# Will this change to a Trainium2 kernel pass its check?

The kernel runs 4 model parts in a row (lintf, samvit, mingru, tinystar) on the 8 cores of one Trainium2 chip. It is written with Tile and Bass and kept as a source tree under src/, which a build step joins into one file. The check builds it, runs it in the instruction-level simulator with the race detector on, and compares the outputs with a reference. The source before the change passes.

## The change

~~~diff
--- a/src/common/act.py
+++ b/src/common/act.py
@@ -4,8 +4,10 @@
     nc.vector.tensor_scalar(out=low, in0=z, scalar1=0.0, scalar2=None, op0=ALU.min)
     nc.scalar.activation(out=up, in_=low, func=ACT.Exp)
     nc.vector.scalar_tensor_tensor(out=out, in0=z, scalar=0.0, in1=up, op0=ALU.max, op1=ALU.add)
-def twice_silu(env, out, z, turn):
-    nc = env.nc
-    nc.scalar.activation(out=turn, in_=z, func=ACT.Tanh, scale=0.5)
-    nc.vector.scalar_tensor_tensor(out=out, in0=turn, scalar=1.0, in1=z, op0=ALU.add, op1=ALU.mult)
+def gelu(env, out, z):
+    return env.nc.scalar.activation(out=out, in_=z, func=ACT.Gelu_apprx_tanh)
+def half_tanh(env, out, z):
+    return env.nc.scalar.activation(out=out, in_=z, func=ACT.Tanh, scale=0.5)
+def twice_silu_of(env, out, z, turn):
+    return env.nc.vector.scalar_tensor_tensor(out=out, in0=turn, scalar=1.0, in1=z, op0=ALU.add, op1=ALU.mult)
 
--- a/src/common/env.py
+++ b/src/common/env.py
@@ -10,6 +10,7 @@
     const: Any = None
     ex: Any = None
     stream: Any = None
+    pipeline: Any = None
     shared: Any = None
     vectors_used: int = 0
     split: Any = None
--- a/src/common/mm.py
+++ b/src/common/mm.py
@@ -1,10 +1,9 @@
 from src.common.types import ALU
 def contract(env, out, steps, opened=False, last=True):
-    done = []
     for i, (lhs, rhs) in enumerate(steps):
         start, stop = not opened and i == 0, last and i == len(steps) - 1
-        done.append(env.nc.tensor.matmul(out, lhsT=lhs, rhs=rhs, start=start, stop=stop))
-    return done[0]
+        done = env.nc.tensor.matmul(out, lhsT=lhs, rhs=rhs, start=start, stop=stop)
+    return done
 def add_rows(env, out, x, late=False):
     n = x.shape[0]
     env.nc.tensor.matmul(
@@ -25,7 +24,8 @@
         cols = slice((first + i) * 128, (first + i + 1) * 128)
         steps = [(weight[:, k, cols], moving(k)) for k in range(kt)]
         out = ps[:, i, :].rearrange("p (s r) -> p s r", s=halves) if halves > 1 else ps[:, i, :]
-        contract(env, out, steps, opened=True, last=i == blocks - 1)
+        done = contract(env, out, steps, opened=True, last=i == blocks - 1)
+    return done
 def warm(env, bank, n, width=512):
     ps = env.arena.bank(bank, [128, width])
     ident = env.const.ident
--- /dev/null
+++ b/src/common/pipeline.py
@@ -0,0 +1,33 @@
+class Round:
+    def __init__(self, first, work, second):
+        self.first, self.work, self.second = first, work, second
+class Pipeline:
+    def __init__(self, env):
+        self.env = env
+        self.made, self.ready, self.closed, self.inner = (
+            env.tc.alloc_semaphore(name) for name in ("made", "ready", "closed", "inner")
+        )
+    def run(self, rounds, products, works, reads):
+        tc, pe = self.env.tc, self.env.nc.tensor
+        done = {(self.ready, len(rounds)): works + products, (self.closed, 1): works + products + reads}
+        done[(self.made, len(rounds))] = []
+        steps = 0
+        def step(instruction, engine):
+            nonlocal steps
+            steps += 1
+            instruction.then_inc(self.inner, 1)
+            engine.wait_ge(self.inner, steps)
+        with tc.tile_critical(done=done):
+            last = None
+            for j, one in enumerate(rounds):
+                one.first().then_inc(self.made, 1)
+                one.work(lambda engine, n=j + 1: engine.wait_ge(self.made, n), step).then_inc(self.ready, 1)
+                if j:
+                    pe.wait_ge(self.ready, j)
+                    rounds[j - 1].second()
+            pe.wait_ge(self.ready, len(rounds))
+            last = rounds[-1].second()
+            last.then_inc(self.closed, 1)
+            if steps:
+                done[(self.inner, steps)] = []
+
--- a/src/common/types.py
+++ b/src/common/types.py
@@ -17,6 +17,8 @@
 PAIR = "hbm"
 def size_of(dtype):
     return 4 if dtype == F32 else 2
+def whole_of(tiles):
+    return [tile[:] for tile in tiles]
 def whole(handle):
     return handle[tuple(slice(None) for _ in handle.shape)]
 
--- a/src/lintf/mlp.py
+++ b/src/lintf/mlp.py
@@ -1,7 +1,9 @@
+from src.common.act import gelu
 from src.common.mm import add_rows, columns_of, contract, split_rows
 from src.common.norms import layer_norm
+from src.common.pipeline import Round
 from src.common.turn import normed_columns
-from src.common.types import ACT, P
+from src.common.types import P, whole_of
 from src.lintf import config as c
 def open_banks(env, plan):
     plan.ps_up = [env.arena.bank(bank, [P, c.CHUNK, c.ROWS]) for bank in c.BANKS["up"]]
@@ -18,20 +20,24 @@
     open_banks(env, plan)
     plan.x1 = split_rows(env, plan.t, "x1", plan.ps_o[:], 0, c.D)
 def mlp(env, plan):
-    nc = env.nc
     hid = plan.t.tile("hid", [P, c.HT, c.ROWS])
-    def down(j):
-        steps = [(hid[:, j * c.CHUNK + i, :], plan.down[j][:, i, :]) for i in range(c.CHUNK)]
-        contract(env, plan.ps_y[:], steps, opened=True, last=j == len(plan.down) - 1)
-    for j, ps in enumerate(plan.ps_up):
-        columns_of(env, ps, plan.up, lambda k: plan.hm[:, k, :], first=j * c.CHUNK)
-        nc.scalar.activation(out=hid[:, j * c.CHUNK : (j + 1) * c.CHUNK, :], in_=ps[:], func=ACT.Gelu_apprx_tanh)
-        if j:
-            down(j - 1)
-        else:
-            for part in plan.x1:
+    def one(j, ps):
+        blocks = slice(j * c.CHUNK, (j + 1) * c.CHUNK)
+        def first():
+            return columns_of(env, ps, plan.up, lambda k: plan.hm[:, k, :], first=blocks.start)
+        def work(start, _):
+            start(env.nc.scalar)
+            return gelu(env, hid[:, blocks, :], ps[:])
+        def second():
+            for part in () if j else plan.x1:
                 add_rows(env, plan.ps_y[:], part[:])
-    down(len(plan.ps_up) - 1)
+            steps = [(hid[:, blocks.start + i, :], plan.down[j][:, i, :]) for i in range(c.CHUNK)]
+            return contract(env, plan.ps_y[:], steps, opened=True, last=j == len(plan.down) - 1)
+        return Round(first, work, second)
+    reads = [plan.hm, plan.up, *plan.down, *plan.x1, env.const.ident]
+    env.pipeline.run(
+        [one(j, ps) for j, ps in enumerate(plan.ps_up)], whole_of([*plan.ps_up, plan.ps_y]), whole_of([hid]), whole_of(reads)
+    )
 def round_out(env, plan):
     env.nc.scalar.copy(out=env.y0[:], in_=plan.ps_y[:])
 
--- a/src/mingru/gates.py
+++ b/src/mingru/gates.py
@@ -1,4 +1,4 @@
-from src.common.act import twice_silu
+from src.common.act import half_tanh, twice_silu_of
 from src.common.mm import contract
 from src.common.norms import rms_norm
 from src.common.turn import normed_columns
@@ -44,7 +44,9 @@
     nc.vector.tensor_tensor_scan(
         out=plan.trail[:], data0=plan.keep[:], data1=plan.feed[:], initial=0.0, op0=ALU.mult, op1=ALU.add
     )
-    twice_silu(env, plan.side[:], ps["y"][:], t.tile("gate", row, F32)[:])
+    gate = t.tile("gate", row, F32)
+    half_tanh(env, gate[:], ps["y"][:])
+    twice_silu_of(env, plan.side[:], ps["y"][:], gate[:])
 def recur(env, plan):
     slots = env.shared["mg_slots"]
     for first, n, at in c.PARTS:
--- a/src/mingru/mlp.py
+++ b/src/mingru/mlp.py
@@ -1,8 +1,9 @@
-from src.common.act import twice_silu
+from src.common.act import half_tanh, twice_silu_of
 from src.common.mm import add_rows, contract, split_rows
 from src.common.norms import rms_norm
+from src.common.pipeline import Round
 from src.common.turn import normed_columns
-from src.common.types import ALU, F32, P
+from src.common.types import ALU, F32, P, whole_of
 from src.mingru import config as c
 def open_projection(env, plan):
     plan.ps_o = env.arena.bank(c.BANKS["o"], [c.SLOT, c.D])
@@ -19,26 +20,38 @@
     plan.x1 = split_rows(env, t, "x1", plan.ps_o[:], 0, c.D)
     hid = t.tile("hid", [P, c.HT, c.SLOT])
     shape = [P, c.GROUP, c.SLOT]
-    for j in range(c.HT // c.GROUP):
-        both = []
-        for name, weight in (("gate", plan.gate), ("up", plan.up)):
-            ps = env.arena.bank(c.BANKS[name][j], shape)
-            for i in range(c.GROUP):
-                m = j * c.GROUP + i
-                steps = [(weight[:, k, m * P : (m + 1) * P], h[:, k, :]) for k in range(c.KT)]
-                contract(env, ps[:, i, :], steps)
-            both.append(ps)
-        twice = t.tile(f"twice{j}", shape, F32)
-        twice_silu(env, twice[:], both[0][:], t.tile(f"turn{j}", shape, F32)[:])
-        nc.vector.scalar_tensor_tensor(
-            out=hid[:, j * c.GROUP : (j + 1) * c.GROUP, :], in0=twice[:], scalar=0.5, in1=both[1][:],
-            op0=ALU.mult, op1=ALU.mult,
-        )
     y = plan.ps_y = env.arena.bank(c.BANKS["down"], [c.SLOT, c.D])
-    for i, part in enumerate(plan.x1):
-        ident = env.const.ident[0 : c.SLOT, 0 : c.SLOT]
-        nc.tensor.matmul(y[:], lhsT=ident, rhs=part[:], start=i == 0, stop=False)
-    contract(env, y[:], [(hid[:, m, :], plan.down[m // c.GROUP][:, m % c.GROUP, :]) for m in range(c.HT)], opened=True)
+    groups = range(c.HT // c.GROUP)
+    ps = {(n, j): env.arena.bank(c.BANKS[n][j], shape) for j in groups for n in ("gate", "up")}
+    scratch = {(n, j): t.tile(f"{n}{j}", shape, F32) for j in groups for n in ("twice", "turn")}
+    def one(j):
+        def first():
+            for name, weight in (("gate", plan.gate), ("up", plan.up)):
+                for i in range(c.GROUP):
+                    m = j * c.GROUP + i
+                    steps = [(weight[:, k, m * P : (m + 1) * P], h[:, k, :]) for k in range(c.KT)]
+                    done = contract(env, ps[name, j][:, i, :], steps)
+            return done
+        def work(start, step):
+            turn, twice = scratch["turn", j], scratch["twice", j]
+            start(nc.scalar)
+            step(half_tanh(env, turn[:], ps["gate", j][:]), nc.vector)
+            step(twice_silu_of(env, twice[:], ps["gate", j][:], turn[:]), nc.vector)
+            return nc.vector.scalar_tensor_tensor(
+                out=hid[:, j * c.GROUP : (j + 1) * c.GROUP, :], in0=twice[:], scalar=0.5, in1=ps["up", j][:],
+                op0=ALU.mult, op1=ALU.mult,
+            )
+        def second():
+            ident = env.const.ident[0 : c.SLOT, 0 : c.SLOT]
+            for i, part in () if j else enumerate(plan.x1):
+                nc.tensor.matmul(y[:], lhsT=ident, rhs=part[:], start=i == 0, stop=False)
+            steps = [(hid[:, j * c.GROUP + i, :], plan.down[j][:, i, :]) for i in range(c.GROUP)]
+            return contract(env, y[:], steps, opened=True, last=j == groups[-1])
+        return Round(first, work, second)
+    reads = [h, plan.gate, plan.up, *plan.down, *plan.x1, env.const.ident]
+    env.pipeline.run(
+        [one(j) for j in groups], whole_of([*ps.values(), y]), whole_of([hid, *scratch.values()]), whole_of(reads)
+    )
 def round_out(env, plan):
     env.nc.scalar.copy(out=env.y2[:], in_=plan.ps_y[:])
 def send_out(env, plan):
--- a/src/samvit/mlp.py
+++ b/src/samvit/mlp.py
@@ -1,7 +1,9 @@
+from src.common.act import gelu
 from src.common.mm import add_rows, columns_of, contract, split_rows
 from src.common.norms import layer_norm
+from src.common.pipeline import Round
 from src.common.turn import normed_columns
-from src.common.types import ACT, P
+from src.common.types import P, whole_of
 from src.samvit import config as c
 OWN, OTHER = slice(0, c.ROWS), slice(c.ROWS, 2 * c.ROWS)
 def open_pair_sums(env, plan, banks, bias):
@@ -9,10 +11,11 @@
     for ps, (a, _) in zip(out, c.WIDE):
         plan.vec.open_rows(ps[:], bias, a, half=True)
     return out
-def send_sums(env, plan, sums, name, steps_of):
+def send_sums(env, plan, sums, name, steps_of=None):
     sent, plan.got = plan.t.tile("sent_" + name, [P, c.D]), env.shared["sv_" + name]
     for i, (ps, (a, z)) in enumerate(zip(sums, c.WIDE)):
-        contract(env, ps[:], steps_of(a, z), opened=True)
+        if steps_of:
+            contract(env, ps[:], steps_of(a, z), opened=True)
         last = (env.nc.vector.tensor_copy if i else env.nc.scalar.copy)(out=sent[OTHER, a:z], in_=ps[OTHER, :])
     env.ex.swap(plan.got[:], sent[OTHER, :])
     return last
@@ -40,17 +43,27 @@
         plan.vec.open_columns(ps[:], "b_up", j * c.CHUNK)
     plan.ps_y = open_pair_sums(env, plan, c.BANKS["y"], "b_down")
 def mlp(env, plan):
-    nc, t = env.nc, plan.t
-    hid = t.tile("hid", [P, c.HT, P])
-    for j, ps in enumerate(plan.ps_up):
-        columns_of(env, ps, plan.up, lambda k: plan.hm[:, :, k, :], first=j * c.CHUNK, halves=2)
-        nc.scalar.activation(out=hid[:, j * c.CHUNK : (j + 1) * c.CHUNK, :], in_=ps[:], func=ACT.Gelu_apprx_tanh)
-    def steps(a, z):
-        return [(hid[:, m, :], plan.down[m // c.CHUNK][:, m % c.CHUNK, a:z]) for m in range(c.HT)]
-    for ps, (a, z) in zip(plan.ps_y, c.WIDE):
-        for part in plan.x1:
-            add_rows(env, ps[OWN, :], part[:, a:z])
-    return send_sums(env, plan, plan.ps_y, "y", steps)
+    hid = plan.t.tile("hid", [P, c.HT, P])
+    def one(j, ps):
+        blocks = slice(j * c.CHUNK, (j + 1) * c.CHUNK)
+        def first():
+            return columns_of(env, ps, plan.up, lambda k: plan.hm[:, :, k, :], first=blocks.start, halves=2)
+        def work(start, _):
+            start(env.nc.scalar)
+            return gelu(env, hid[:, blocks, :], ps[:])
+        def second():
+            for y, (a, z) in zip(plan.ps_y, c.WIDE):
+                for part in () if j else plan.x1:
+                    add_rows(env, y[OWN, :], part[:, a:z])
+                steps = [(hid[:, blocks.start + i, :], plan.down[j][:, i, a:z]) for i in range(c.CHUNK)]
+                done = contract(env, y[:], steps, opened=True, last=j == c.CHUNKS - 1)
+            return done
+        return Round(first, work, second)
+    reads = [plan.hm, plan.up, *plan.down, *plan.x1, env.const.ident]
+    env.pipeline.run(
+        [one(j, ps) for j, ps in enumerate(plan.ps_up)], whole_of([*plan.ps_up, *plan.ps_y]), whole_of([hid]), whole_of(reads)
+    )
+    return send_sums(env, plan, plan.ps_y, "y")
 def finish(env, plan):
     for ps, (a, z) in zip(plan.ps_y, c.WIDE):
         add_rows(env, ps[OWN, :], plan.got[:, a:z], late=True)
--- a/src/schedule.py
+++ b/src/schedule.py
@@ -3,6 +3,7 @@
 from src.common.handover import Handover
 from src.common.mm import warm
 from src.common.order import by_hand, load_table
+from src.common.pipeline import Pipeline
 from src.common.stream import Stream
 from src.common.types import ACT, P
 from src.lintf import config as lf
@@ -59,7 +60,7 @@
     env.split = {}
     with by_hand(env), env.tc.collective(replica_groups=GROUP, shared_outs=env.shared.remote(), sems=SLOTS) as cc:
         env.ex = Exchange(env, cc)
-        env.stream = Stream(env, 8)
+        env.stream, env.pipeline = Stream(env, 8), Pipeline(env)
         a, b, g, d = Lintf(env), Samvit(env), Mingru(env), Tinystar(env)
         lintf(env, a, b, g, d)
         samvit(env, a, b, g, d)
--- a/src/tinystar/mlp.py
+++ b/src/tinystar/mlp.py
@@ -1,7 +1,9 @@
+from src.common.act import gelu
 from src.common.mm import add_rows, contract
 from src.common.norms import layer_norm
+from src.common.pipeline import Round
 from src.common.turn import normed_columns
-from src.common.types import ACT, ALU, F32, P
+from src.common.types import ALU, F32, P, whole_of
 from src.tinystar import config as c
 def open_projection(env, plan):
     plan.ps_o = [env.arena.bank(bank, [c.ROWS, z - a]) for bank, (a, z) in zip(c.BANKS["o"], c.WIDE)]
@@ -26,18 +28,27 @@
     for first, ps in parts:
         env.nc.scalar.copy(out=plan.x1[:, first : first + ps.shape[1]], in_=ps)
 def mlp(env, plan):
-    nc, t, w, ps = env.nc, plan.t, plan.weights, plan.ps_up
-    for m in range(c.HT):
-        cols = slice(m * P, (m + 1) * P)
-        out = ps[:, m, :].rearrange("p (r t) -> p r t", t=c.ROWS)
-        steps = [(w["w_up"][:, k, cols], plan.hm[:, :, k * c.ROWS : (k + 1) * c.ROWS]) for k in range(c.KT)]
-        contract(env, out, steps, opened=True, last=m == c.HT - 1)
-    hid = t.tile("hid", [P, c.HT, c.TOTAL])
-    nc.scalar.activation(out=hid[:], in_=ps[:], func=ACT.Gelu_apprx_tanh)
-    part = t.tile("part", [c.TOTAL, c.D])
-    for i, (a, z) in enumerate(c.WIDE):
-        ps = env.arena.bank(c.BANKS["part"][i], [c.TOTAL, z - a])
-        contract(env, ps[:], [(hid[:, m, :], w["w_down"][:, m, a:z]) for m in range(c.HT)])
+    nc, t, w, up = env.nc, plan.t, plan.weights, plan.ps_up
+    hid, part = t.tile("hid", [P, c.HT, c.TOTAL]), t.tile("part", [c.TOTAL, c.D])
+    sums = [env.arena.bank(bank, [c.TOTAL, z - a]) for bank, (a, z) in zip(c.BANKS["part"], c.WIDE)]
+    def first():
+        for m in range(c.HT):
+            cols = slice(m * P, (m + 1) * P)
+            out = up[:, m, :].rearrange("p (r t) -> p r t", t=c.ROWS)
+            steps = [(w["w_up"][:, k, cols], plan.hm[:, :, k * c.ROWS : (k + 1) * c.ROWS]) for k in range(c.KT)]
+            done = contract(env, out, steps, opened=True, last=m == c.HT - 1)
+        return done
+    def work(start, _):
+        start(nc.scalar)
+        return gelu(env, hid[:], up[:])
+    def second():
+        for ps, (a, z) in zip(sums, c.WIDE):
+            done = contract(env, ps[:], [(hid[:, m, :], w["w_down"][:, m, a:z]) for m in range(c.HT)])
+        return done
+    env.pipeline.run(
+        [Round(first, work, second)], whole_of([up, *sums]), whole_of([hid]), whole_of([plan.hm, w["w_up"], w["w_down"]])
+    )
+    for i, (ps, (a, z)) in enumerate(zip(sums, c.WIDE)):
         (nc.vector.tensor_copy if i else nc.scalar.copy)(out=part[:, a:z], in_=ps[:])
     plan.parts = env.shared["ts_parts"]
     env.ex.scatter_all(plan.parts[:], part[:], "R (S t) f -> S (R t) f")
~~~

## Review

The change moves four MLP stages into hand-synchronised critical sections inside the Tile schedule. Which pages of docs speak of critical sections and their done mapping?

~~~text
$ grep -rnE 'tile_critical|critical' docs
(library or docs, not printed)
~~~

The change adds four semaphores named made, ready, closed and inner. Which lines of src already use critical sections, semaphores, waits or increments?

~~~text
$ grep -rnE 'critical|semaphore|wait_ge|then_inc|twice_silu|send_sums|order|by_hand' src
src/tinystar/cache.py:14:def order_values(env, plan):
src/samvit/mlp.py:12:def send_sums(env, plan, sums, name, steps_of):
src/samvit/mlp.py:25:    return send_sums(env, plan, plan.ps_o, "o", lambda a, z: [(plan.mixed[:, k, :], w[:, k, a:z]) for k in range(c.PAIRS)])
src/samvit/mlp.py:53:    return send_sums(env, plan, plan.ps_y, "y", steps)
src/schedule.py:5:from src.common.order import by_hand, load_table
src/schedule.py:60:    with by_hand(env), env.tc.collective(replica_groups=GROUP, shared_outs=env.shared.remote(), sems=SLOTS) as cc:
src/schedule.py:161:    ts_cache.order_values(env, d)
src/common/act.py:7:def twice_silu(env, out, z, turn):
src/common/stream.py:2:from src.common.order import follow
src/common/stream.py:8:        self.ring = [env.tc.alloc_semaphore(f"stream{i}") for i in range(ring)]
src/common/stream.py:12:        vectors = tc.alloc_semaphore(f"vectors{self.sections}")
src/common/stream.py:14:        with tc.tile_critical(done=done) as section:
src/common/stream.py:17:                    queue.dma_start(out=dst, in_=src).then_inc(vectors, 16)
src/common/stream.py:23:                    queue.wait_ge(self.ring[slot], counts[slot])
src/common/stream.py:24:                queue.dma_start(out=dst, in_=src, max_dma_last_dim=RUN).then_inc(self.ring[slot], 16)
src/common/order.py:4:def by_hand(env):
src/common/order.py:10:    env.tc.add_manual_dep(later, earlier.ins.name, WAIT, reason="order by hand")
src/mingru/gates.py:1:from src.common.act import twice_silu
src/mingru/gates.py:47:    twice_silu(env, plan.side[:], ps["y"][:], t.tile("gate", row, F32)[:])
src/mingru/mlp.py:1:from src.common.act import twice_silu
src/mingru/mlp.py:32:        twice_silu(env, twice[:], both[0][:], t.tile(f"turn{j}", shape, F32)[:])
src/build.py:179:    order, begun = [], set()
src/build.py:185:            if x not in begun and (x in m.strong or not any(needs(x, y, set()) for y in begun - set(order))):
src/build.py:187:        order.append(name)
src/build.py:193:    for name in order:
src/build.py:202:    print(f"{target.name}: {len(order)} modules, {len(out)} lines")
~~~

In that output stream.py uses them, on lines 8 to 24; order.py has by_hand and a manual dependency. The docs grep pointed to 02-tile.md lines 118 to 155. Does a section with done clear its semaphores, and what must the done mapping list?

~~~text
$ cat -n docs/trainium-docs/programming-models/02-tile.md | sed -n '114,190p'
(library or docs, not printed)
~~~

The guide says sections count from their entry, the dictionary may grow in the body, and inner order is the kernel's duty. The src grep showed stream.py as the present user of sections. How does it count its semaphores from one section to the next?

~~~text
$ cat -n src/common/stream.py | sed -n '1,42p'
1	from src.common.arena import KB, bytes_of
2	from src.common.order import follow
3	SMALL = 48 * KB
4	RUN = 1536
5	class Stream:
6	    def __init__(self, env, ring):
7	        self.env, self.n, self.sections = env, 0, 0
8	        self.ring = [env.tc.alloc_semaphore(f"stream{i}") for i in range(ring)]
9	    def run(self, loads, after=None, queue=None):
10	        tc, queue = self.env.tc, queue or self.env.nc.sync
11	        done, counts, small, together = {}, [0] * len(self.ring), 0, []
12	        vectors = tc.alloc_semaphore(f"vectors{self.sections}")
13	        self.sections += 1
14	        with tc.tile_critical(done=done) as section:
15	            for tile, dst, src in loads:
16	                if size_of_load(dst) < SMALL:
17	                    queue.dma_start(out=dst, in_=src).then_inc(vectors, 16)
18	                    small += 16
19	                    together.append(tile)
20	                    continue
21	                slot = self.n % len(self.ring)
22	                if counts[slot]:
23	                    queue.wait_ge(self.ring[slot], counts[slot])
24	                queue.dma_start(out=dst, in_=src, max_dma_last_dim=RUN).then_inc(self.ring[slot], 16)
25	                counts[slot] += 16
26	                done.setdefault((self.ring[slot], counts[slot]), []).append(tile)
27	                self.n += 1
28	            if small:
29	                done[(vectors, small)] = together
30	        if after is not None:
31	            follow(self.env, section, after)
32	def size_of_load(dst):
33	    return dst.shape[0] * bytes_of(dst.shape, dst.dtype)
34	def by_rows(weight):
35	    return weight.rearrange("(k p) n -> p k n", p=128)
36	def by_runs(weight):
37	    return weight.rearrange("(p k) n -> p k n", p=128)
38	def pieces(tile, src, count=1):
39	    kt = tile.shape[1]
40	    step = -(-kt // count)
41	    parts = [slice(k, min(k + step, kt)) for k in range(0, kt, step)]
42	    return [(tile[:], tile[:, k, :], src[:, k, :]) for k in parts]
~~~

stream.py uses one growing done mapping per section. For the mingru section, which counts HT, GROUP, KT and which bank numbers does its config give?

~~~text
$ cat -n src/mingru/config.py | sed -n '1,16p'
1	from src.common.types import ALL
2	PREFIX = "mingru_"
3	ROWS, BLOCK, BLOCKS = 320, 64, 5
4	D, KT = 512, 4
5	CHANNELS = 1024
6	NEXT, REST, FIRST_NEXT = 12, 28, 224
7	REST_AT, SLOT = 32, 60
8	PARTS = ((FIRST_NEXT, NEXT, 0), (0, REST, REST_AT))
9	HID, HT, GROUP = 1536, 12, 6
10	EPS, SHIFT = 1e-6, 1.5
11	SHARDS = {
12	    PREFIX + "w_y": (None, ALL), PREFIX + "w_u": (None, ALL), PREFIX + "w_f": (None, ALL),
13	    PREFIX + "b_u": (ALL,), PREFIX + "b_f": (ALL,),
14	}
15	VECTORS = dict(rows=("b_u", "b_f", "b_o"), runs=(("g_a", 1), ("g_m", 1)))
16	BANKS = dict(vec=3, turn_a=(3, 7), f=4, u=5, y=6, o=6, turn_m=(2, 3), gate=(4, 0), up=(5, 1), down=6)
~~~

The diff shows the new mingru body sharing the semaphore inner between ACT and DVE steps. Which banks, tiles and engines does the present mingru MLP use?

~~~text
$ cat -n src/mingru/mlp.py | sed -n '1,52p'
1	from src.common.act import twice_silu
2	from src.common.mm import add_rows, contract, split_rows
3	from src.common.norms import rms_norm
4	from src.common.turn import normed_columns
5	from src.common.types import ALU, F32, P
6	from src.mingru import config as c
7	def open_projection(env, plan):
8	    plan.ps_o = env.arena.bank(c.BANKS["o"], [c.SLOT, c.D])
9	    plan.vec.open_rows(plan.ps_o[:], "b_o")
10	    add_rows(env, plan.ps_o[:], plan.x[:])
11	def project(env, plan):
12	    steps = [(plan.g[:, r, :], plan.weights["w_o"][:, r, :]) for r in range(8)]
13	    return contract(env, plan.ps_o[:], steps, opened=True)
14	def mlp(env, plan):
15	    nc, t = env.nc, plan.t
16	    xn = rms_norm(env, t, "m", plan.ps_o[:], c.EPS)
17	    h = t.tile("hm", [P, c.KT, c.SLOT])
18	    normed_columns(env, c.BANKS["turn_m"], xn, lambda k: h[:, k, :], plan.vec, "g_m", None, c.KT, runs=True)
19	    plan.x1 = split_rows(env, t, "x1", plan.ps_o[:], 0, c.D)
20	    hid = t.tile("hid", [P, c.HT, c.SLOT])
21	    shape = [P, c.GROUP, c.SLOT]
22	    for j in range(c.HT // c.GROUP):
23	        both = []
24	        for name, weight in (("gate", plan.gate), ("up", plan.up)):
25	            ps = env.arena.bank(c.BANKS[name][j], shape)
26	            for i in range(c.GROUP):
27	                m = j * c.GROUP + i
28	                steps = [(weight[:, k, m * P : (m + 1) * P], h[:, k, :]) for k in range(c.KT)]
29	                contract(env, ps[:, i, :], steps)
30	            both.append(ps)
31	        twice = t.tile(f"twice{j}", shape, F32)
32	        twice_silu(env, twice[:], both[0][:], t.tile(f"turn{j}", shape, F32)[:])
33	        nc.vector.scalar_tensor_tensor(
34	            out=hid[:, j * c.GROUP : (j + 1) * c.GROUP, :], in0=twice[:], scalar=0.5, in1=both[1][:],
35	            op0=ALU.mult, op1=ALU.mult,
36	        )
37	    y = plan.ps_y = env.arena.bank(c.BANKS["down"], [c.SLOT, c.D])
38	    for i, part in enumerate(plan.x1):
39	        ident = env.const.ident[0 : c.SLOT, 0 : c.SLOT]
40	        nc.tensor.matmul(y[:], lhsT=ident, rhs=part[:], start=i == 0, stop=False)
41	    contract(env, y[:], [(hid[:, m, :], plan.down[m // c.GROUP][:, m % c.GROUP, :]) for m in range(c.HT)], opened=True)
42	def round_out(env, plan):
43	    env.nc.scalar.copy(out=env.y2[:], in_=plan.ps_y[:])
44	def send_out(env, plan):
45	    rows = env.shared["mg_out"]
46	    pieces = [
47	        (lambda r, f=first, n=n: rows[f + r * n : f + (r + 1) * n, :], env.y2[at : at + n, :])
48	        for first, n, at in c.PARTS
49	    ]
50	    env.ex.to_root("mg", pieces)
51	def store(env):
52	    env.ex.at_root("mg", env.shared["mg_out"][:, :], env.outs[2][:, :])
~~~

HT 12 and GROUP 6 give two mingru rounds, and config places gate in banks 4 and 0, up in 5 and 1, down in 6. The guide says that a done mapping may not name non-tile memory whose bytes also belong to a pool, or to a tensor other than an alias of it; the compile stops on that. How does handover.py make shared tensors?

~~~text
$ cat -n src/common/handover.py | sed -n '1,19p'
1	from src.common.types import BF16
2	class Handover:
3	    def __init__(self, env):
4	        self.env, self.t, self.got, self.own = env, env.arena.tenant("shared", "sh"), {}, {}
5	    def receive(self, name, shape, clear=False):
6	        self.got[name] = self.t.tile(name, shape)
7	        if clear:
8	            self.env.nc.vector.memset(self.got[name][:], 0.0)
9	    def receive_dram(self, name, shape):
10	        self.got[name] = self.env.nc.dram_tensor(name, shape, BF16)
11	    def keep(self, name, shape, clear=False):
12	        self.own[name] = self.t.tile(name, shape)
13	        if clear:
14	            self.env.nc.vector.memset(self.own[name][:], 0.0)
15	        return self.own[name]
16	    def __getitem__(self, name):
17	        return self.own[name] if name in self.own else self.got[name]
18	    def remote(self):
19	        return [tile[tuple(slice(None) for _ in tile.shape)] for tile in self.got.values()]
~~~

handover.py makes received SBUF memory as arena tiles. The bank numbers of the other stages and the objects under up, down, gate, hm decide sharing; which lines set them?

~~~text
$ grep -rnE 'down =|\.up =|\.gate =|\.hm|plan\.hm =|self\.(up|down|gate|hm)|CHUNK|up=|part=|WIDE =|y=|vec=|o=|down=' src
src/tinystar/config.py:7:PAST, MAIN, CHUNKS, REST = 704, 5, 6, 64
src/tinystar/config.py:14:WIDE = ((0, 512), (512, 768))
src/tinystar/config.py:23:    vec=3, cache=(7, 3), turn_a=(2, 7), q=(3, 4), new=5, turn_q=6, s=(0, 2), pt=(4, 5), mix=7, o=(0, 1), turn_m=(2, 7),
src/tinystar/config.py:24:    up=3, part=(4, 5), y=(6, 0),
src/tinystar/mlp.py:23:    plan.hm = env.shared["ts_h"]
src/tinystar/mlp.py:24:    env.ex.gather_all(plan.hm[:], own[:].rearrange("p k t -> p (k t)"), "R p f -> S p R f")
src/tinystar/mlp.py:33:        steps = [(w["w_up"][:, k, cols], plan.hm[:, :, k * c.ROWS : (k + 1) * c.ROWS]) for k in range(c.KT)]
src/tinystar/attn.py:16:    plan.pt = t.tile("pt", [P, c.CHUNKS, c.DUOS * c.LANES])
src/tinystar/attn.py:28:        turned = env.arena.bank(c.BANKS["pt"][i], [P, c.CHUNKS, rows], BF16)
src/tinystar/attn.py:29:        for j in range(c.CHUNKS):
src/tinystar/attn.py:33:        last = c.CHUNKS - 1
src/tinystar/attn.py:42:        for j in range(c.CHUNKS):
src/samvit/config.py:9:HID, HT, CHUNK, CHUNKS = 1536, 12, 4, 3
src/samvit/config.py:13:WIDE = ((0, 512), (512, 768))
src/samvit/config.py:21:    vec=0, turn_a=(0, 7), k=1, v=2, q=4, s=(5, 6), pt=(7, 0), mix=1, o=(2, 3), turn_m=(7, 0), up=(4, 5, 6), y=(1, 0),
src/samvit/mlp.py:31:    plan.hm = env.shared["sv_hm"]
src/samvit/mlp.py:32:    last = normed_columns(env, c.BANKS["turn_m"], xn, lambda k: plan.hm[:, 0, k, :], plan.vec, "g_m", "b_m", c.KT)
src/samvit/mlp.py:33:    env.ex.swap(plan.hm[:, 1, :, :], plan.hm[:, 0, :, :])
src/samvit/mlp.py:38:    plan.ps_up = [env.arena.bank(bank, [P, c.CHUNK, P]) for bank in c.BANKS["up"]]
src/samvit/mlp.py:40:        plan.vec.open_columns(ps[:], "b_up", j * c.CHUNK)
src/samvit/mlp.py:46:        columns_of(env, ps, plan.up, lambda k: plan.hm[:, :, k, :], first=j * c.CHUNK, halves=2)
src/samvit/mlp.py:47:        nc.scalar.activation(out=hid[:, j * c.CHUNK : (j + 1) * c.CHUNK, :], in_=ps[:], func=ACT.Gelu_apprx_tanh)
src/samvit/mlp.py:49:        return [(hid[:, m, :], plan.down[m // c.CHUNK][:, m % c.CHUNK, a:z]) for m in range(c.HT)]
src/samvit/plan.py:14:        self.up = self.w.tile("up", [P, c.KT, c.HID])
src/samvit/plan.py:15:        self.down = [self.w.tile(f"down{j}", [P, c.CHUNK, c.D]) for j in range(c.CHUNKS)]
src/samvit/plan.py:23:        return pieces(self.up, by_rows(whole(env.ins[c.PREFIX + "w_up"])), 6)
src/samvit/plan.py:26:        for j, tile in enumerate(self.down):
src/samvit/plan.py:27:            out += pieces(tile, down[:, j * c.CHUNK : (j + 1) * c.CHUNK, :], 2)
src/mingru/config.py:16:BANKS = dict(vec=3, turn_a=(3, 7), f=4, u=5, y=6, o=6, turn_m=(2, 3), gate=(4, 0), up=(5, 1), down=6)
src/mingru/plan.py:13:        self.gate, self.up = (self.w.tile(name, [P, c.KT, c.HID]) for name in ("gate", "up"))
src/mingru/plan.py:14:        self.down = [self.w.tile(f"down{j}", [P, c.GROUP, c.D]) for j in range(c.HT // c.GROUP)]
src/mingru/plan.py:23:        out = pieces(self.gate, by_runs(get("w_mgate"))) + pieces(self.up, by_runs(get("w_mup")))
src/mingru/plan.py:24:        down = by_rows(get("w_mdown"))
src/mingru/plan.py:25:        for j, tile in enumerate(self.down):
src/lintf/config.py:7:HID, HT, CHUNK = 2048, 16, 4
src/lintf/config.py:15:    vec=7, turn_a=(0, 4), k=1, q=2, v=3, state=(4, 5), total=6, num=7, den=0, turn_x=(2, 3), o=1, turn_m=(0, 7),
src/lintf/config.py:16:    up=(2, 3, 4, 5), y=6,
src/lintf/mlp.py:7:    plan.ps_up = [env.arena.bank(bank, [P, c.CHUNK, c.ROWS]) for bank in c.BANKS["up"]]
src/lintf/mlp.py:10:        plan.vec.open_columns(ps[:], "b_mup", j * c.CHUNK)
src/lintf/mlp.py:14:    plan.hm = plan.t.tile("hm", [P, c.KT, c.ROWS])
(49 lines in all)
~~~

samvit banks are 4, 5, 6 for up and 1, 0 for y; lintf banks are 2 to 5 for up and 6 for y. The inner semaphore takes ACT and DVE increments in the mingru body. Which lines of lib name the detector's rules?

~~~text
$ grep -rnE 'RaceCondition|SemaphoreRace|class .*Race|PsumBankConflict|happens.before|race.detector' lib/concourse
(library or docs, not printed)
~~~

The lib grep pointed to race_detector.pyi lines 41 to 141, with a class SemaphoreRace. lintf and tinystar bodies have one gelu per round. Which rules do the stub's comments give for mixed increments?

~~~text
$ cat -n lib/concourse/race_detector.pyi | sed -n '30,109p'
(library or docs, not printed)
~~~

race_detector.pyi lines 41 and 42 name SemaphoreRace but those lines give no rule. Does the mixed counting on inner stop the check?

## Verdict

1. The change turns four MLP loops into tile_critical sections with done. Before, Tile added the waits between PE, ACT and DVE. Inside a section the kernel must add them.
2. Counts across sections: the Tile guide says that the values in done count from the entry and that an increment of a listed semaphore waits for the previous section's count to be complete, so reusing made, ready and closed is sound. The key for inner is added before the section closes, which is allowed.
3. made is incremented by PE, ready by one engine per section, closed by the last matmul. These are sound. lintf, samvit and tinystar issue one gelu per round and never call step.
4. Banks: mingru uses gate 4 and 0, up 5 and 1, down 6, with no overlap. samvit uses up 4, 5, 6 and y 1, 0. lintf uses 2 to 5 and 6. Handover tensors in SBUF are tiles. The mingru scratch tiles keep their shapes and number.
5. Deciding risk: mingru has HT 12 / GROUP 6 = 2 rounds. Per round, ACT's half_tanh and DVE's twice_silu_of both increment inner. DVE must see inner >= 2 before the last product reads twice0. PE issues first(1) without waiting for ready 1, and ACT's second tanh waits for made >= 2 alone. Nothing orders it after DVE's first silu. So 2 can be tanh0 plus silu0, or tanh0 plus tanh1.
6. The wait can be met by different increments. Timing likely hides it, but the detector likely reports it. Open: the detector's exact rule, weighed as small.

Forecast: semaphore race.

## The check

~~~text
tile_stack_lintf_samvit_mingru_tinystar.py: 40 modules, 1606 lines
E   concourse.bass_interp.WorkerRaceCondition: Worker process crashed during simulation: 1 (exit code 1), 2 (exit code 1), 3 (exit code 1), 4 (exit code 1), 5 (exit code 1), 6 (exit code 1), 7 (exit code 1), 8 (exit code 1)
E   Worker 1 raised bass_rust.SemaphoreRace: Activation (I-5519) increments semaphore 129:inner from 2 to 3 and is not ordered after DVE (I-5469)'s wait for it >= 2, which can be met by DVE (I-5467) (incremented it to 2) and also by this update: on hardware the wait may pass after either.
E   (The other workers' errors are in this exception's `raised`, and on stderr.)
1 failed
~~~

## Finding the cause

The check stopped with SemaphoreRace on inner: ACT's increment from 2 to 3 is unordered after DVE's wait for 2. The patch gives each stage of step its own semaphore. Does the kernel pass once tanh and silu no longer share a count?

The message names semaphore inner: ACT I-5519 increments it from 2 to 3, unordered after DVE I-5469's wait for 2, which DVE I-5467 met. In Pipeline.run, step puts every increment on self.inner. In work of src/mingru/mlp.py, ACT's half_tanh and DVE's twice_silu_of both go through step, twice over, because HT 12 / GROUP 6 gives two rounds. Round 0 should count tanh 1, silu 2. But PE issues first() of round 1 before it waits for ready 1, and the tanh of round 1 waits for made 2 alone. Its increment can thus take the count to 2 before silu 0 does, and DVE's last product could read twice0 too early. The change's single semaphore for two engines set this off.

~~~diff
--- a/src/common/pipeline.py
+++ b/src/common/pipeline.py
@@ -4,19 +4,18 @@
 class Pipeline:
     def __init__(self, env):
         self.env = env
-        self.made, self.ready, self.closed, self.inner = (
-            env.tc.alloc_semaphore(name) for name in ("made", "ready", "closed", "inner")
+        self.made, self.ready, self.closed, *self.inner = (
+            env.tc.alloc_semaphore(name) for name in ("made", "ready", "closed", "inner0", "inner1")
         )
     def run(self, rounds, products, works, reads):
         tc, pe = self.env.tc, self.env.nc.tensor
         done = {(self.ready, len(rounds)): works + products, (self.closed, 1): works + products + reads}
         done[(self.made, len(rounds))] = []
-        steps = 0
-        def step(instruction, engine):
-            nonlocal steps
-            steps += 1
-            instruction.then_inc(self.inner, 1)
-            engine.wait_ge(self.inner, steps)
+        steps = [0] * len(self.inner)
+        def step(instruction, engine, stage):
+            steps[stage] += 1
+            instruction.then_inc(self.inner[stage], 1)
+            engine.wait_ge(self.inner[stage], steps[stage])
         with tc.tile_critical(done=done):
             last = None
             for j, one in enumerate(rounds):
@@ -28,6 +27,7 @@
             pe.wait_ge(self.ready, len(rounds))
             last = rounds[-1].second()
             last.then_inc(self.closed, 1)
-            if steps:
-                done[(self.inner, steps)] = []
+            for inner, count in zip(self.inner, steps):
+                if count:
+                    done[(inner, count)] = []
 
--- a/src/mingru/mlp.py
+++ b/src/mingru/mlp.py
@@ -35,8 +35,8 @@
         def work(start, step):
             turn, twice = scratch["turn", j], scratch["twice", j]
             start(nc.scalar)
-            step(half_tanh(env, turn[:], ps["gate", j][:]), nc.vector)
-            step(twice_silu_of(env, twice[:], ps["gate", j][:], turn[:]), nc.vector)
+            step(half_tanh(env, turn[:], ps["gate", j][:]), nc.vector, 0)
+            step(twice_silu_of(env, twice[:], ps["gate", j][:], turn[:]), nc.vector, 1)
             return nc.vector.scalar_tensor_tensor(
                 out=hid[:, j * c.GROUP : (j + 1) * c.GROUP, :], in0=twice[:], scalar=0.5, in1=ps["up", j][:],
                 op0=ALU.mult, op1=ALU.mult,
~~~

The check likely passes. inner0 is then incremented by ACT's tanh instructions and inner1 by DVE's silu instructions, each engine in its own order, so each awaited value has one increment that can reach it. The overlap of the rounds stays as the change intended.

~~~text
tile_stack_lintf_samvit_mingru_tinystar.py: 40 modules, 1606 lines
Relative error of output 0 in the simulator: 2.725e-03
Relative error of output 1 in the simulator: 3.810e-03
Relative error of output 2 in the simulator: 4.899e-03
Relative error of output 3 in the simulator: 5.425e-03
1 passed
~~~

The fix was run again with one part left out at a time (lines of the changed kernel):
- src/common/pipeline.py:7: needed; without it: E   TypeError: object of type 'bass_rust.SemaphoreHandle' has no len()
- src/common/pipeline.py:14: needed; without it: E   TypeError: 'int' object is not iterable
- src/common/pipeline.py:31: needed; without it: E   TypeError: unhashable type: 'list'
- src/mingru/mlp.py:38: needed; without it: E   TypeError: common_pipeline__Pipeline.run.<locals>.step() missing 1 required positional argument: 'stage'

## Why

In src/common/pipeline.py, step put each of its increments on the semaphore inner. In src/mingru/mlp.py, work passed it ACT's half_tanh and DVE's twice_silu_of, in two rounds. Inside the section, the tanh of round 1 waited for made at 2, which PE reached without waiting for DVE's silu of round 0. DVE's wait for inner at 2, which guards the read of twice0, could therefore be met by both tanh increments. The check raised SemaphoreRace, naming ACT's increment from 2 to 3 as not ordered after that wait. With inner0 for tanh and inner1 for silu, and the order of the rounds kept, the check passed.

In these runs, one count shared by ACT's tanh and DVE's silu failed, while a count for each passed, as did the earlier source, whose mingru loop had no semaphore of its own.

Read before the verdict: docs/trainium-docs/programming-models/02-tile.md:114-190, src/common/stream.py:1-42, src/mingru/config.py:1-16, src/mingru/mlp.py:1-52, src/common/handover.py:1-19, lib/concourse/race_detector.pyi:30-109.
